# Will this change to a Trainium2 kernel pass its check?

The kernel runs 4 model parts in a row (lintf, samvit, mingru, tinystar) on the 8 cores of one Trainium2 chip. It is written with Tile and Bass and kept as a source tree under src/, which a build step joins into one file. The check builds it, runs it in the instruction-level simulator with the race detector on, and compares the outputs with a reference. The source before the change passes.

## The change

~~~diff
--- a/src/lintf/second.py
+++ b/src/lintf/second.py
@@ -2,15 +2,18 @@
 from src.common.kit import OP, P
 from src.lintf import plan
 from src.lintf.config import EPS, HT, KT, N, WIDTH
-def output(k, s, half, mixed):
+def projected(k, s, half, mixed=None):
     b = plan.REST[half]
-    x, mix, x2, x2b = k.t["lin_x"], k.t["lin_mix"], k.t["lin_x2"], k.t["lin_x2b"]
+    x, mix = k.t["lin_x"], k.t["lin_mix"]
     residual = lambda m: (x[:, m * P : (m + 1) * P], k.t["ident"][:, half * N : half * N + N])
     w = mm.column_blocks([k.w["lin_wo"]], KT)
     out, m = project.project(k, s, b["out"], w, lambda kt: mix[:, kt, :], KT, KT, N, "lintf_b_o", residual, ready=lambda kt: [mixed])
     mm.idle(k, s, half, b["norm"][0])
-    xb, xf = project.split_sum(k, s, "lin", out, b["out"], [m])
-    s.holds(x, mix, x2, x2b, k.t["ident"], k.t["vec_lintf"], k.slot_of["lin_wo"])
+    s.holds(x, mix, k.t["ident"], k.t["vec_lintf"], k.slot_of["lin_wo"], k.banks[b["out"]])
+    return out, m
+def output(k, s, half, out, m):
+    xb, xf = project.split_sum(k, s, "lin", out, plan.REST[half]["out"], [m])
+    s.holds(k.t["lin_x2"], k.t["lin_x2b"])
     return xf, xb
 def normed(k, s, half, xf, xb):
     b, x2, x2b = plan.REST[half], k.t["lin_x2"], k.t["lin_x2b"]
--- a/src/mingru/plan.py
+++ b/src/mingru/plan.py
@@ -32,4 +32,5 @@
 F, U, Y = 4, 5, 6
 OUT, NORM = 7, (None, 0)
 GATE, UP, DOWN, ROWS, IDLE = 1, 2, 3, 4, 5
+TURN = (4, 5, 6, 7)
 
--- a/src/mingru/second.py
+++ b/src/mingru/second.py
@@ -3,29 +3,39 @@
 from src.common.kit import ACT, OP, P
 from src.mingru import plan
 from src.mingru.config import CT, EPS, HT, KT, N, WIDTH
-def attend(k, s):
+def attend(k, s, turner):
     z, own, x2, x2b = (k.t["min_" + n] for n in ("z", "own", "x2", "x2b"))
     residual = lambda m: (k.t["ident"][:], own[:, m, :])
     w = lambda kt, m: k.w["min_wo"][:, kt, m * P : (m + 1) * P]
     out, m = project.project(k, s, plan.OUT, w, lambda kt: z[:, kt, :], CT, KT, N, "mingru_b_o", residual, late=True)
+    turner.turn(2)
     xb, xf = project.split_sum(k, s, "min", out, plan.OUT, [m])
-    idle = (4, 5, plan.IDLE)
-    norm.feature_norm(k, s, "min", x2[:], x2b[:], k.t["min_hm"], range(KT), WIDTH, EPS, "mingru_g_m", None, plan.NORM, (xf, xb), idle)
+    marks = norm.squares(k, s, "min", x2[:], x2b[:], range(KT), WIDTH, None, plan.NORM, (xf, xb), (0, 0, 0))
+    turner.turn(1)
+    ready = norm.normalize(k, s, "min", x2[:], k.t["min_hm"], range(KT), WIDTH, EPS, "mingru_g_m", None, plan.NORM, marks)
     tables.use(k, "silu")
     s.holds(z, own, x2, x2b, *(k.t["min_" + n] for n in ("sq", "t", "rstd", "hm")), k.slot_of["min_wo"])
     s.holds(*(k.t[n] for n in ("ident", "ones", EPS, "vec_mingru", "cols_mingru")))
-def mlp(k, s):
+    return xf, ready
+def mlp(k, s, xf, ready, turner):
     h, act, hid, x2, y = (k.t["min_" + n] for n in ("hm", "act", "hid", "x2", "y"))
     outs, marks = [bank(k, b, [P, HT, N]) for b in (plan.GATE, plan.UP)], []
     for out, name in zip(outs, ("gate", "up")):
         w = mm.column_blocks([k.w[f"min_{name}{i}"] for i in range(3)], KT)
-        marks.append(mm.chain(s.pe, ((out[:, m, :], w(kt, m), h[:, kt, :]) for m in range(HT) for kt in range(KT))))
+        marks.append(mm.chain(s.pe, ((out[:, m, :], w(kt, m), h[:, kt, :]) for m in range(HT) for kt in range(KT)), after=ready[:1]))
+    turner.copy(s.dve.tensor_copy)
+    turner.copy(s.act.copy)
+    turner.copy(s.dve.tensor_copy)
+    turner.turn(3)
     m = s.act.activation(act[:], outs[0], ACT.Silu, after=[marks[0]], last=[k.banks[plan.GATE]])
     m = s.dve.tensor_tensor(hid[:], outs[1], act[:], OP.mult, after=[marks[1], m], last=[k.banks[plan.UP]])
+    turner.copy(s.act.copy)
+    turner.copy(s.act.copy)
+    turner.copy(s.dve.tensor_copy)
     out = bank(k, plan.DOWN, [P, KT, N])
     w = mm.row_blocks([k.w["min_down0"], k.w["min_down1"]], 8)
     m = mm.chain(s.pe, mm.features(lambda m: out[:, m, :], w, lambda kt: hid[:, kt, :], range(HT), range(KT)), after=[m])
-    m = s.dve.tensor_tensor(y[:], out, x2[:], OP.add, after=[m], last=[k.banks[plan.DOWN]])
+    m = s.dve.tensor_tensor(y[:], out, x2[:], OP.add, after=[xf, m], last=[k.banks[plan.DOWN]])
     s.holds(h, act, hid, x2, y, *(k.slot_of[f"min_{n}"] for n in ("gate0", "gate1", "gate2", "down0", "down1")))
     return m
 
--- a/src/mingru/stats.py
+++ b/src/mingru/stats.py
@@ -6,10 +6,11 @@
 def half_bias(k, s, cols):
     s.dve.tensor_scalar(k.t["min_halfb"][:], vectors.column(k, "mingru_b_f"), 1.5, 0.5, OP.add, OP.mult, after=[cols])
     s.holds(k.t["min_halfb"], k.t["cols_mingru"])
-def normed(k, s, m):
+def normed(k, s, m, between):
     x, sq, rs, sh, xg = k.t["sam_y"][:, 0:KT, :], k.t["min_ssq"], k.t["min_srs"], k.t["min_sh"], k.t["min_sxg"]
     g = s.dve.tensor_tensor(xg[:], x, vectors.spread(k, "mingru_g_a", 0, KT, 64), OP.mult, after=[m])
     m = s.act.activation(sq[:], x, ACT.Square, after=[m])
+    between()
     var = bank(k, plan.STATS, [P, 64])
     m = mm.chain(s.pe, ((var, k.t["ones"][:], sq[:, kt, :]) for kt in range(KT)), after=[m])
     m = norm.inverse_root(k, s, rs[:], var, 1.0 / WIDTH, EPS, [m], last=[k.banks[plan.STATS]])
--- a/src/schedule.py
+++ b/src/schedule.py
@@ -65,7 +65,7 @@
         vectors.columns(k, s, "lintf", 2)
     k.filler = sam_bias.filler(k)
     with section(k, "lin_attend1") as s:
-        x2 = lin_second.output(k, s, 1, mix.mixed(k, s, 1, mix.state(k, s)))
+        x2 = lin_second.output(k, s, 1, *lin_second.projected(k, s, 1, mix.mixed(k, s, 1, mix.state(k, s))))
         ready = lin_second.normed(k, s, 1, *x2)
         tables.use(k, "gelu")
         ring = Ring(*lin_plan.REST[1]["ring"])
@@ -77,12 +77,9 @@
 def first_half_mixed(k):
     with section(k, "lin_mixed0") as s:
         mix.mixed(k, s, 0)
-def first_half_output(k):
-    with section(k, "lin_output0") as s:
-        lin_second.output(k, s, 0, None)
-def first_half_norm(k, first):
+def first_half_norm(k):
     with section(k, "lin_norm0") as s:
-        lin_second.norm_piece(k, s, 0, first)
+        lin_second.normed(k, s, 0, None, None)
 def first_half_mlp(k):
     with section(k, "lin_mlp0") as s:
         ring = Ring(*lin_plan.REST[0]["ring"])
@@ -124,8 +121,6 @@
     take(1, "flag_sums")
     with section(k, "sam_own") as s:
         sam_second.own(k, s)
-    first_half_output(k)
-    first_half_norm(k, True)
     tables.use(k, "ln_exp")
 def mingru(k, take):
     with section(k, "sam_finish") as s:
@@ -133,19 +128,18 @@
     exchange.all_gather(k, "x", k.t["min_x"][:], k.t["sam_y"][:, 0:4, :].rearrange(FLAT), "R p c -> S p R c")
     with section(k, "min_stats") as s:
         s.raises(k.t["flag_normed"], s.dve)
-        stats.normed(k, s, None)
+        between = []
+        stats.normed(k, s, None, lambda: between.extend(lin_second.projected(k, s, 0)))
     exchange.all_gather(k, "normed", k.t["min_h"][:], k.t["min_sh"][:].rearrange(FLAT), "R p c -> S p R c")
     take(2, "flag_normed", pause=1.5)
-    first_half_norm(k, False)
+    with section(k, "lin_output0") as s:
+        lin_second.output(k, s, 0, between[0], None)
+    first_half_norm(k)
     tables.use(k, "silu")
-    with section(k, "tin_pair_keys") as s:
-        tin_keys.pair_keys(k, s)
-    with section(k, "tin_turn") as s:
-        tin_keys.turn(k, s, range(6))
     with section(k, "tin_cols") as s:
         vectors.columns(k, s, "tinystar", 4)
     with section(k, "sam_rows") as s:
-        rows.to_rows(k, s, k.t["sam_y"], k.t["sam_rows"][:], sam_plan.ROWS, copy=s.dve.tensor_copy)
+        rows.to_rows(k, s, k.t["sam_y"], k.t["sam_rows"][:], sam_plan.ROWS)
         s.holds(k.t["sam_y"], k.t["sam_rows"], k.t["ident"])
     with section(k, "min_gates") as s:
         s.raises(k.t["flag_z"], s.dve)
@@ -155,6 +149,8 @@
     take(6, "flag_z")
     with section(k, "min_own") as s:
         own.run(k, s)
+    with section(k, "tin_pair_keys") as s:
+        tin_keys.pair_keys(k, s)
     first_half_mlp(k)
     outputs.send(k, "y1")
     outputs.send(k, "y0", 0)
@@ -162,10 +158,9 @@
     take(2)
     outputs.store(k, "y1")
     outputs.store(k, "y0")
-    with section(k, "min_attend") as s:
-        min_second.attend(k, s)
-    with section(k, "min_mlp") as s:
-        min_second.mlp(k, s)
+    with section(k, "min_last") as s:
+        turner = tin_keys.Turner(k, s, min_plan.TURN)
+        min_second.mlp(k, s, *min_second.attend(k, s, turner), turner)
     tables.use(k, "ln_exp")
 def tinystar(k, take):
     with section(k, "tin_attention") as s:
--- a/src/tinystar/keys.py
+++ b/src/tinystar/keys.py
@@ -27,18 +27,22 @@
     tail = pair_up(k, s, "tin_k", k.slot_of["lin_wk"])
     for a in (0, 64):
         s.dve.tensor_copy(tail[:, :, a : a + 64], k.w["tin_k_tail"])
-def turn(k, s, pairs):
-    main, tail, kt, tt = k.w["tin_k2"], k.w["tin_k2_tail"], k.t["tin_kt"], k.t["tin_tt"]
-    ring = Ring(*plan.TURN)
-    for c in pairs:
-        b, credit = ring.take()
-        ps = bank(k, b, [P, 6, P], BF)
-        tiles = [(ps[:, j, :], main[:, c, j].rearrange("p a e -> p (a e)")) for j in range(MAIN)] + [(ps[:, MAIN, :], tail[:, c, :])]
-        m = mm.transposes(s.pe, tiles, k.t["ident"][:], after=credit)
-        copy = (s.dve.tensor_copy, s.act.copy)[c % 3 == 1]
-        copy(kt[:, c], ps[:, 0:MAIN], after=[m])
-        ring.free(b, copy(tt[:, c], ps[:, MAIN]))
-    s.holds(kt, tt, k.t["ident"], k.slot_of["lin_wk"], *(k.banks[b] for b in plan.TURN))
+class Turner:
+    def __init__(self, k, s, banks):
+        self.k, self.s, self.ring, self.next, self.turned = k, s, Ring(*banks), 0, []
+        s.holds(k.t["tin_kt"], k.t["tin_tt"], k.t["ident"], k.slot_of["lin_wk"], *(k.banks[b] for b in banks))
+    def turn(self, n):
+        k, main, tail = self.k, self.k.w["tin_k2"], self.k.w["tin_k2_tail"]
+        for c in range(self.next, self.next + n):
+            b, credit = self.ring.take()
+            ps = bank(k, b, [P, 6, P], BF)
+            tiles = [(ps[:, j, :], main[:, c, j].rearrange("p a e -> p (a e)")) for j in range(MAIN)] + [(ps[:, MAIN, :], tail[:, c, :])]
+            self.turned.append((c, b, ps, mm.transposes(self.s.pe, tiles, k.t["ident"][:], after=credit)))
+        self.next += n
+    def copy(self, copy):
+        c, b, ps, m = self.turned.pop(0)
+        copy(self.k.t["tin_kt"][:, c], ps[:, 0:MAIN], after=[m])
+        self.ring.free(b, copy(self.k.t["tin_tt"][:, c], ps[:, MAIN]))
 def pair_values(k, s):
     tail = pair_up(k, s, "tin_v", k.slot_of["tin_k"])
     m = s.dve.memset(tail, 0.0)
--- a/src/tinystar/plan.py
+++ b/src/tinystar/plan.py
@@ -35,7 +35,6 @@
     ("odd", "tin_y", [P, 6, 12], BF),
     ("recv", "tin_rows", [96, 768], BF),
 ]
-TURN = (1, 2)
 NORM_A = (0, 1)
 Q, SWAP, KN, VN = 2, 3, 4, 0
 S, MAX = (5, 6, 7), 1
~~~

## Review

The diff moves the tinystar key turning and the first-half output of lintf into later sections of src/schedule.py, and moves tin_pair_keys past min_own. The hunks of src/schedule.py leave out the lines between them. Which sections and calls stand in run and lintf, and in what order?

~~~text
$ cat -n src/schedule.py | sed -n '20,99p'
20	from src.samvit import project_in
21	from src.samvit import second as sam_second
22	from src.tinystar import attention as tin_attention
23	from src.tinystar import keys as tin_keys
24	from src.tinystar import loads as tin_loads
25	from src.tinystar import plan as tin_plan
26	from src.tinystar import queries
27	from src.tinystar import second as tin_second
28	SLOTS = 16
29	FLAT = "p a b -> p (a b)"
30	ORDER = [*range(16), 6, 7, 8, 9, 1, 11, 12, 13, 14, 0, 2]
31	PLANS = (consts.PLAN, vectors.PLAN, lin_plan.TENSORS, sam_plan.TENSORS, min_plan.TENSORS, tin_plan.TENSORS)
32	def run(tc, ins, outs):
33	    with ExitStack() as es:
34	        k = Kit(tc, ins, outs)
35	        es.enter_context(arena.placed(k, PLANS, SLOTS, min_plan.APART))
36	        k.gathers = outputs.gathers(k)
37	        es.enter_context(exchange.opened(k, k.gathers))
38	        es.enter_context(tc.manual_schedule())
39	        groups = [*lin_loads.loads(ins), *sam_loads.loads(ins), *min_loads.loads(ins), *tin_loads.loads(ins)]
40	        groups[15:15] = [tin_loads.past(ins, "k")]
41	        groups[24:24] = [tin_loads.past(ins, "v")]
42	        take = Stream(k, groups, ORDER).take
43	        setup.first(k, take)
44	        lintf(k, take)
45	        samvit(k, take)
46	        mingru(k, take)
47	        tinystar(k, take)
48	def warm(k, n, b):
49	    with section(k, "warm") as s:
50	        mm.idle(k, s, n, b)
51	def lintf(k, take):
52	    with section(k, "lin_in") as s:
53	        s.raises(k.t["flag_state"], s.act, s.dve)
54	        state.run(k, s, norm_in.run(k, s, norm_in.stats(k, s)))
55	    exchange.all_gather(k, "state", k.t["lin_parts"][:], k.t["lin_part"][:].rearrange(FLAT), "R p c -> S p R c")
56	    take(7, "flag_state", pause=1.5)
57	    with section(k, "lin_q") as s:
58	        query.run(k, s)
59	    with section(k, "sam_bias_in") as s:
60	        sam_bias.prepare(k, s)
61	    vectors.load(k, "samvit", k.pool)
62	    vectors.load(k, "mingru", k.pool)
63	    setup.zeros(k)
64	    with section(k, "cols_lintf") as s:
65	        vectors.columns(k, s, "lintf", 2)
66	    k.filler = sam_bias.filler(k)
67	    with section(k, "lin_attend1") as s:
68	        x2 = lin_second.output(k, s, 1, mix.mixed(k, s, 1, mix.state(k, s)))
69	        ready = lin_second.normed(k, s, 1, *x2)
70	        tables.use(k, "gelu")
71	        ring = Ring(*lin_plan.REST[1]["ring"])
72	        sam_bias.collect(k, s, ring)
73	        lin_second.down(k, s, ring, 1, x2[0], lin_second.up(k, s, ring, ready))
74	    tables.use(k, "ln_exp")
75	    with section(k, "cols_samvit") as s:
76	        vectors.columns(k, s, "samvit", 3)
77	def first_half_mixed(k):
78	    with section(k, "lin_mixed0") as s:
79	        mix.mixed(k, s, 0)
80	def first_half_output(k):
81	    with section(k, "lin_output0") as s:
82	        lin_second.output(k, s, 0, None)
83	def first_half_norm(k, first):
84	    with section(k, "lin_norm0") as s:
85	        lin_second.norm_piece(k, s, 0, first)
86	def first_half_mlp(k):
87	    with section(k, "lin_mlp0") as s:
88	        ring = Ring(*lin_plan.REST[0]["ring"])
89	        marks = lin_second.up(k, s, ring)
90	        tables.use(k, "ln_exp")
91	        m = lin_second.down(k, s, ring, 0, None, marks)
92	        rows.to_rows(k, s, k.t["lin_y0"], k.t["lin_rows0"][:], lin_plan.REST[0]["rows"], [m])
93	        s.holds(k.t["lin_rows0"])
94	def samvit(k, take):
95	    with section(k, "sam_norm") as s:
96	        project_in.normed(k, s)
97	    with section(k, "sam_k") as s:
98	        s.raises(k.t["flag_k"], s.act)
99	        project_in.keys(k, s)
~~~

The lines showed the order of run and lintf: groups holds weight groups, lines 40 to 42 insert two past groups and hand them with ORDER to Stream, whose take is passed on. They did not show samvit beyond line 99 or mingru. Which sections, take counts and calls stand around the moved calls there?

~~~text
$ cat -n src/schedule.py | sed -n '100,179p'
100	    exchange.pair_swap(k, "k", [(k.t["sam_k"][:, 1], k.t["sam_k"][:, 0])])
101	    take(7, "flag_k")
102	    with section(k, "sam_v") as s:
103	        project_in.values(k, s)
104	    exchange.pair_swap(k, "v", [(k.t["sam_v"][64:128, :], k.t["sam_v"][0:64, :])])
105	    with section(k, "sam_q") as s:
106	        project_in.queries(k, s)
107	        rows.to_rows(k, s, k.t["lin_y1"], k.t["lin_rows1"][:], lin_plan.REST[1]["rows"])
108	        s.holds(k.t["lin_rows1"], k.t["lin_y1"])
109	    outputs.send(k, "y0", 1)
110	    vectors.load(k, "tinystar", k.pool)
111	    first_half_mixed(k)
112	    with section(k, "sam_attention") as s:
113	        sam_second.attend(k, s, sam_attention.run(k, s))
114	    exchange.pair_swap(k, "hidden_in", [(k.t["sam_hp"][:], k.t["sam_ho"][:])])
115	    tables.use(k, "gelu")
116	    with section(k, "sam_up_own") as s:
117	        sam_second.up(k, s, "o")
118	    with section(k, "min_cols") as s:
119	        stats.half_bias(k, s, vectors.columns(k, s, "mingru", 0))
120	    with section(k, "sam_sums") as s:
121	        s.raises(k.t["flag_sums"], s.act)
122	        sam_second.sums(k, s)
123	    exchange.pair_swap(k, "sums", [(k.t["sam_recv"][:], k.t["sam_send"][:])])
124	    take(1, "flag_sums")
125	    with section(k, "sam_own") as s:
126	        sam_second.own(k, s)
127	    first_half_output(k)
128	    first_half_norm(k, True)
129	    tables.use(k, "ln_exp")
130	def mingru(k, take):
131	    with section(k, "sam_finish") as s:
132	        sam_second.finish(k, s, 4)
133	    exchange.all_gather(k, "x", k.t["min_x"][:], k.t["sam_y"][:, 0:4, :].rearrange(FLAT), "R p c -> S p R c")
134	    with section(k, "min_stats") as s:
135	        s.raises(k.t["flag_normed"], s.dve)
136	        stats.normed(k, s, None)
137	    exchange.all_gather(k, "normed", k.t["min_h"][:], k.t["min_sh"][:].rearrange(FLAT), "R p c -> S p R c")
138	    take(2, "flag_normed", pause=1.5)
139	    first_half_norm(k, False)
140	    tables.use(k, "silu")
141	    with section(k, "tin_pair_keys") as s:
142	        tin_keys.pair_keys(k, s)
143	    with section(k, "tin_turn") as s:
144	        tin_keys.turn(k, s, range(6))
145	    with section(k, "tin_cols") as s:
146	        vectors.columns(k, s, "tinystar", 4)
147	    with section(k, "sam_rows") as s:
148	        rows.to_rows(k, s, k.t["sam_y"], k.t["sam_rows"][:], sam_plan.ROWS, copy=s.dve.tensor_copy)
149	        s.holds(k.t["sam_y"], k.t["sam_rows"], k.t["ident"])
150	    with section(k, "min_gates") as s:
151	        s.raises(k.t["flag_z"], s.dve)
152	        gates.run(k, s)
153	    tables.use(k, "gelu")
154	    exchange.all_to_all(k, "z", k.t["min_z"][:], k.t["min_zs"][:].rearrange(FLAT), "R p (S c) -> S p R c")
155	    take(6, "flag_z")
156	    with section(k, "min_own") as s:
157	        own.run(k, s)
158	    first_half_mlp(k)
159	    outputs.send(k, "y1")
160	    outputs.send(k, "y0", 0)
161	    warm(k, 4, 3)
162	    take(2)
163	    outputs.store(k, "y1")
164	    outputs.store(k, "y0")
165	    with section(k, "min_attend") as s:
166	        min_second.attend(k, s)
167	    with section(k, "min_mlp") as s:
168	        min_second.mlp(k, s)
169	    tables.use(k, "ln_exp")
170	def tinystar(k, take):
171	    with section(k, "tin_attention") as s:
172	        ready = queries.normed(k, s)
173	        q = queries.spread_heads(k, s, ready)
174	        mk, mv = queries.new_key_value(k, s)
175	        less = tin_attention.maxima(k, s, q, mk)
176	        paired = tin_keys.pair_values(k, s)
177	        p = tin_attention.probabilities(k, s, less)
178	        tin_second.attend(k, s, tin_attention.values(k, s, p, mv, paired))
179	    tables.use(k, "gelu")
~~~

Line 155 showed take(6) standing between the old place of tin_pair_keys and the new one, lines 155 and 162 showed take(6) and take(2) standing between the old place of tin_turn and the turning in min_last, and mingru and tinystar lie open to line 179. take comes from Stream in line 42. How does src/common/stream.py bind a group to a slot, and what does a reload of a slot wait for?

~~~text
$ cat -n src/common/stream.py | sed -n '1,60p'
1	from math import prod
2	from src.common.arena import SLOT
3	from src.common.kit import P
4	RUN = 1024
5	SEMS = 4
6	PATTERNS = {1: ("p (a) -> p a",), 2: ("p (a b) -> p a b",), 3: ("p (a b c) -> p a b c",)}
7	def whole(src, *shape):
8	    return [(lambda v: v, src)], shape
9	def strips(run, src, *shape):
10	    n = shape[-1]
11	    return [(lambda v, c=c: v[:, :, c : min(c + run, n)], src[:, :, c : min(c + run, n)]) for c in range(0, n, run)], shape
12	def cols(w, lo=0, hi=None, run=RUN):
13	    hi = w.shape[1] if hi is None else hi
14	    return strips(run, w[:, lo:hi].rearrange("(k p) n -> p k n", p=P), w.shape[0] // P, hi - lo)
15	def rows(w, lo, hi, run=RUN):
16	    return strips(run, w[lo * P : hi * P, :].rearrange("(k p) n -> p k n", p=P), hi - lo, w.shape[1])
17	def side_by_side(*ws):
18	    kk, n = ws[0].shape
19	    pieces = [(lambda v, i=i: v[:, :, i, :], w[:, :].rearrange("(k p) n -> p k n", p=P)) for i, w in enumerate(ws)]
20	    return pieces, (kk // P, len(ws), n)
21	class Stream:
22	    def __init__(self, k, groups, order):
23	        self.k, self.groups, self.order, self.next = k, list(groups), order, 0
24	        self.sems = [k.tc.alloc_semaphore(f"load{i}") for i in range(SEMS)]
25	        self.gates = k.tc.alloc_semaphore("gate")
26	    def load(self):
27	        k, i, group, sem = self.k, self.order[self.next], self.groups[self.next], self.sems[self.next % SEMS]
28	        slot, at, n, done = k.slots[i], 0, 0, {}
29	        with k.tc.tile_critical(name=f"load{self.next}", done=done):
30	            for name, (pieces, shape) in group:
31	                size = prod(shape)
32	                view = slot[:, at : at + size].rearrange(*PATTERNS[len(shape)], **dict(zip("abc", shape)))
33	                for select, src in pieces:
34	                    k.sp.dma_start(out=select(view), in_=src).then_inc(sem, 16)
35	                    n += 16
36	                k.w[name], k.slot_of[name] = view, slot
37	                at += size
38	            assert at <= SLOT, group
39	            done[(sem, n)] = [slot[:]]
40	        self.next += 1
41	    def gate(self, names, sent=False, pause=0):
42	        k, ts = self.k, [self.k.t[name][:] for name in names]
43	        with k.tc.tile_critical(name=f"gate{self.next}", done={(self.gates, 1): ts}):
44	            (k.sp.clobber_nop if sent else k.sp.keepalive_nop)([k.sp.lower_ap(t) for t in ts])
45	            if pause:
46	                k.sp.nop(cycle_cnt=int(pause * 1200))
47	            k.sp.nop().then_inc(self.gates, 1)
48	    def take(self, n, *names, sent=False, pause=0):
49	        if names:
50	            self.gate(names, sent, pause)
51	        for _ in range(n):
52	            self.load()
~~~

The hunk of src/tinystar/keys.py shows Turner and the removed turn, with pair_up above them, and both hold the slot of lin_wk. How does pair_up place tin_k2 and its tail, what does it read, and what does pair_keys hold when its section ends?

~~~text
$ cat -n src/tinystar/keys.py | sed -n '1,60p'
1	from src.common import mm
2	from src.common.arena import bank
3	from src.common.kit import BF, OP, P
4	from src.common.ring import Ring
5	from src.tinystar import plan
6	from src.tinystar.config import FAR, MAIN, PAIRS
7	def masks(k, s):
8	    m = k.t["tin_masks"]
9	    view = m[:].rearrange("p i (c a h) -> p i c a h", c=PAIRS, a=2)
10	    z = s.pool.memset(m[:], 0.0)
11	    s.pool.memset(view[0:64, 0, :, 1, :], FAR, after=[z])
12	    s.pool.memset(view[64:128, 0, :, 0, :], FAR)
13	    by_seq = m[:, 1].rearrange("p (b h) -> p b h", h=12)
14	    s.pool.affine_select(by_seq, by_seq, [[-1, 12], [0, 12]], OP.is_equal, FAR, base=0, channel_multiplier=1)
15	    for name in ("q", "kn", "vn"):
16	        s.pool.memset(k.t["tin_" + name][:], 0.0)
17	    s.holds(m, *(k.t["tin_" + n] for n in ("q", "kn", "vn")))
18	def pair_up(k, s, name, slot):
19	    main = k.w[name].rearrange("p (c a) (j e) -> p c a j e", a=2, e=64)
20	    dst = slot[:, 0:3840].rearrange("p (c j a e) -> p c j a e", c=PAIRS, j=MAIN, a=2)
21	    for a in range(2):
22	        s.dve.tensor_copy(dst[:, :, :, a, :], main[:, :, a])
23	    k.w[name + "2"], k.w[name + "2_tail"] = dst, slot[:, 3840:4608].rearrange("p (c e) -> p c e", c=PAIRS)
24	    s.holds(slot, k.slot_of[name])
25	    return k.w[name + "2_tail"]
26	def pair_keys(k, s):
27	    tail = pair_up(k, s, "tin_k", k.slot_of["lin_wk"])
28	    for a in (0, 64):
29	        s.dve.tensor_copy(tail[:, :, a : a + 64], k.w["tin_k_tail"])
30	def turn(k, s, pairs):
31	    main, tail, kt, tt = k.w["tin_k2"], k.w["tin_k2_tail"], k.t["tin_kt"], k.t["tin_tt"]
32	    ring = Ring(*plan.TURN)
33	    for c in pairs:
34	        b, credit = ring.take()
35	        ps = bank(k, b, [P, 6, P], BF)
36	        tiles = [(ps[:, j, :], main[:, c, j].rearrange("p a e -> p (a e)")) for j in range(MAIN)] + [(ps[:, MAIN, :], tail[:, c, :])]
37	        m = mm.transposes(s.pe, tiles, k.t["ident"][:], after=credit)
38	        copy = (s.dve.tensor_copy, s.act.copy)[c % 3 == 1]
39	        copy(kt[:, c], ps[:, 0:MAIN], after=[m])
40	        ring.free(b, copy(tt[:, c], ps[:, MAIN]))
41	    s.holds(kt, tt, k.t["ident"], k.slot_of["lin_wk"], *(k.banks[b] for b in plan.TURN))
42	def pair_values(k, s):
43	    tail = pair_up(k, s, "tin_v", k.slot_of["tin_k"])
44	    m = s.dve.memset(tail, 0.0)
45	    for a in (0, 64):
46	        last = s.dve.tensor_copy(tail[a : a + 64, :, a : a + 64], k.w["tin_v_tail"][a : a + 64], after=[m])
47	    return last
~~~

Stream.load lines 27 to 37 showed that load number next fills slot ORDER[next] and rebinds slot_of, and keys.py lines 18 to 29 that pair_keys writes columns 0 to 4608 of the slot of lin_wk from tin_k and tin_k_tail. Hazards to check: take(6) or take(2) may reload that slot or the slot of tin_k; banks 4 to 7 of TURN; the guard of tin_kt and tin_tt. Which groups, in order, does the loads list of lintf hold?

~~~text
$ grep -rnE '\b(cols|rows|whole|strips|side_by_side|past|own|group)\(|"(lin|sam|min|tin)_[a-z0-9_]*", |take\(|return|lin_wk|SLOT\b|for .* in .*range' src/lintf/loads.py
3:    yield [("lin_wk", cols(ins["lintf_w_k"])), ("lin_wv", cols(ins["lintf_w_v"]))]
4:    yield [("lin_wq", cols(ins["lintf_w_q"])), ("lin_wo", cols(ins["lintf_w_o"]))]
5:    for i in range(2):
6:        yield [(f"lin_up{i}", cols(ins["lintf_w_mup"], i * 1024, i * 1024 + 1024))]
7:    for i in range(2):
8:        yield [(f"lin_down{i}", rows(ins["lintf_w_mdown"], i * 8, i * 8 + 8))]
~~~

These lines cover the loads of lintf alone. The hunk of src/tinystar/keys.py names the tiles tin_kt and tin_tt and the slot of lin_wk. Where do the slot names lin_wk, tin_k and tin_v, the tiles tin_kt and tin_tt, the bank plan names OUT, NORM, STATS and TURN, and the calls of take appear in src/?

~~~text
$ grep -rnE 'lin_wk|tin_k[t"_]|"kt"|"tt"|tin_tt|tin_v|lin_x2|"x2b?"|^REST|STATS|TURN|^OUT|^NORM|take\(' src
src/tinystar/plan.py:3:    ("keys", "tin_kt", [P, 6, 5, P], BF),
src/tinystar/plan.py:4:    ("keys", "tin_tt", [P, 6, P], BF),
src/tinystar/plan.py:8:    ("keys", "tin_vn", [P, P], BF),
src/tinystar/plan.py:38:TURN = (1, 2)
src/tinystar/plan.py:39:NORM_A = (0, 1)
src/tinystar/plan.py:43:OUT, NORM_M = 4, (5, 6)
src/tinystar/attention.py:8:    kt, tt, q, kn, mask = (k.t["tin_" + n] for n in ("kt", "tt", "q", "kn", "masks"))
src/tinystar/attention.py:47:    s.holds(p, *(k.t["tin_" + n] for n in ("kt", "tt", "q", "kn", "masks")), *(k.banks[b] for b in plan.S))
src/tinystar/attention.py:51:    main, tail = k.w["tin_v2"], k.w["tin_v2_tail"]
src/tinystar/attention.py:71:    s.holds(vn, rinv, mix, tmp, p, k.t["ones"], k.t["swap"], k.slot_of["tin_k"], *(k.banks[b] for b in (plan.MIX, plan.ACROSS)))
src/tinystar/keys.py:27:    tail = pair_up(k, s, "tin_k", k.slot_of["lin_wk"])
src/tinystar/keys.py:29:        s.dve.tensor_copy(tail[:, :, a : a + 64], k.w["tin_k_tail"])
src/tinystar/keys.py:31:    main, tail, kt, tt = k.w["tin_k2"], k.w["tin_k2_tail"], k.t["tin_kt"], k.t["tin_tt"]
src/tinystar/keys.py:32:    ring = Ring(*plan.TURN)
src/tinystar/keys.py:34:        b, credit = ring.take()
src/tinystar/keys.py:41:    s.holds(kt, tt, k.t["ident"], k.slot_of["lin_wk"], *(k.banks[b] for b in plan.TURN))
src/tinystar/keys.py:43:    tail = pair_up(k, s, "tin_v", k.slot_of["tin_k"])
src/tinystar/keys.py:46:        last = s.dve.tensor_copy(tail[a : a + 64, :, a : a + 64], k.w["tin_v_tail"][a : a + 64], after=[m])
src/tinystar/second.py:8:    y, mix, x2, x2b, hn = k.t["min_y"], *(k.t["tin_" + n] for n in ("mix", "x2", "x2b", "hn"))
src/samvit/plan.py:41:NORM_A, K, V, Q = (4, 5), 6, (7, 4), 5
src/samvit/plan.py:43:OUT, NORM_M = 2, (3, 0)
src/schedule.py:56:    take(7, "flag_state", pause=1.5)
src/schedule.py:101:    take(7, "flag_k")
src/schedule.py:124:    take(1, "flag_sums")
src/schedule.py:138:    take(2, "flag_normed", pause=1.5)
src/schedule.py:155:    take(6, "flag_z")
src/schedule.py:162:    take(2)
src/common/stream.py:48:    def take(self, n, *names, sent=False, pause=0):
src/common/gelu.py:7:        ms, (b, credit) = range(lo, min(lo + per, hts)), ring.take()
src/common/gelu.py:18:        ms, (b, credit) = range(lo, lo + per), ring.take()
src/common/ring.py:4:    def take(self):
src/setup.py:14:    take(1)
src/setup.py:16:    take(1)
src/mingru/stats.py:13:    var = bank(k, plan.STATS, [P, 64])
src/mingru/stats.py:15:    m = norm.inverse_root(k, s, rs[:], var, 1.0 / WIDTH, EPS, [m], last=[k.banks[plan.STATS]])
src/mingru/plan.py:30:APART = [(("lin_x2", "lin_hn", "lin_hid", "lin_y0"), ("min_own", "min_zs")), (("lin_x2", "lin_hn"), ("min_th", "min_feed", "min_side", "min_keep", "min_shut", "min_trail"))]
src/mingru/plan.py:31:STATS = 3
src/mingru/plan.py:33:OUT, NORM = 7, (None, 0)
src/mingru/second.py:7:    z, own, x2, x2b = (k.t["min_" + n] for n in ("z", "own", "x2", "x2b"))
src/mingru/second.py:18:    h, act, hid, x2, y = (k.t["min_" + n] for n in ("hm", "act", "hid", "x2", "y"))
(53 lines in all)
~~~

Line 3 of src/lintf/loads.py showed lin_wk in load 0, so slot 0; setup lines 14 and 16 plus 7, 7, 1, 2 and 6 make 25, so line 162 reloads ORDER[25], slot 0, before Turner reads it. The file list of tile names stayed incomplete (53 lines). How do SLOT, slots, placed and bank in src/common/arena.py make tiles, and who shares bytes?

~~~text
$ cat -n src/common/arena.py | sed -n '1,70p'
1	from contextlib import contextmanager
2	from src.common.kit import BF, F32, P
3	PRIVATE = ("const", "recv", "keys")
4	SHARED = ("even", "odd")
5	SLOT = 4608
6	def size_of(shape, dtype):
7	    n = 4 if dtype == F32 else 2
8	    for s in shape[1:]:
9	        n *= s
10	    return (n + 31) // 32 * 32
11	def layout(plans, slots):
12	    end = {r: 0 for r in PRIVATE + SHARED}
13	    spots = {}
14	    for plan in plans:
15	        at = {r: end[r] if r in PRIVATE else 0 for r in end}
16	        for region, name, shape, dtype, *over in plan:
17	            assert name not in spots, name
18	            if over:
19	                spots[name] = spots[over[0]]
20	                continue
21	            spots[name] = (region, at[region])
22	            at[region] += size_of(shape, dtype)
23	        for r in end:
24	            end[r] = max(end[r], at[r])
25	    base, total = {}, slots * SLOT * 2
26	    for r in PRIVATE + SHARED:
27	        base[r], total = total, total + end[r]
28	    return {name: base[region] + at for name, (region, at) in spots.items()}, total
29	def check_apart(plans, spots, apart):
30	    size = {name: size_of(shape, dtype) for plan in plans for _, name, shape, dtype, *_ in plan}
31	    for ones, others in apart:
32	        for a in ones:
33	            for b in others:
34	                assert spots[a] + size[a] <= spots[b] or spots[b] + size[b] <= spots[a], (a, b)
35	@contextmanager
36	def placed(k, plans, slots, apart=()):
37	    nc = k.nc
38	    spots, total = layout(plans, slots)
39	    check_apart(plans, spots, apart)
40	    with nc.sbuf_tensor("arena", [P, total // 2], BF) as arena:
41	        base = nc.lookup_mloc(arena).addr
42	        for plan in plans:
43	            for _, name, shape, dtype, *_ in plan:
44	                k.t[name] = nc.alloc_sbuf_tensor_at(name, list(shape), dtype, offset=base + spots[name])
45	        k.slots = [nc.alloc_sbuf_tensor_at(f"slot{i}", [P, SLOT], BF, offset=base + i * SLOT * 2) for i in range(slots)]
46	        k.banks = [nc.alloc_psum_tensor(f"bank{i}", [P, 512], F32) for i in range(8)]
47	        yield
48	def bank(k, i, shape, dtype=F32, base=0):
49	    n = 1
50	    for s in shape[1:]:
51	        n *= s
52	    ap = k.banks[i][:, :]
53	    if dtype == BF:
54	        ap = ap.bitcast(BF)
55	    ap = ap[base : base + shape[0], 0:n]
56	    if len(shape) == 3:
57	        ap = ap.rearrange("p (a b) -> p a b", a=shape[1])
58	    return ap
~~~

Lines 11 to 28 of arena.py showed even and odd regions starting at zero again for each plan, so lintf and mingru tiles can share bytes; slots are fixed tensors. The call at line 127 of the old order read lin_x and lin_mix earlier than min_stats does now. What regions do the lintf and mingru plans give lin_x and the tiles of min_stats?

~~~text
$ grep -rnE '"(even|odd)", "(lin|min)_|^REST|"out"|"norm"|^STATS|^OUT|^GATE|^    [01]: dict|"recv", "min_' src
src/tinystar/plan.py:43:OUT, NORM_M = 4, (5, 6)
src/samvit/plan.py:32:    ("odd", "min_xt", [P, 4, 320], BF, "sam_x2"),
src/samvit/plan.py:38:    ("odd", "lin_rows0", [64, 512], BF, "sam_pt"),
src/samvit/plan.py:43:OUT, NORM_M = 2, (3, 0)
src/mingru/plan.py:3:    ("recv", "min_h", [P, 8, 256], BF),
src/mingru/plan.py:4:    ("recv", "min_x", [P, 8, 256], BF),
src/mingru/plan.py:5:    ("odd", "min_sh", [P, 4, 64], BF),
src/mingru/plan.py:6:    ("odd", "min_srs", [P, 64], F32),
src/mingru/plan.py:7:    ("recv", "min_z", [P, 8, 40], BF),
src/mingru/plan.py:8:    ("odd", "min_ssq", [P, 4, 64], BF),
src/mingru/plan.py:9:    ("odd", "min_sxg", [P, 4, 64], F32),
src/mingru/plan.py:10:    ("even", "min_own", [P, 4, 40], BF),
src/mingru/plan.py:12:    ("even", "min_th", [P, 320], F32),
src/mingru/plan.py:13:    ("even", "min_feed", [P, 320], F32),
src/mingru/plan.py:14:    ("even", "min_side", [P, 320], F32),
src/mingru/plan.py:15:    ("even", "min_keep", [P, 320], F32),
src/mingru/plan.py:16:    ("even", "min_shut", [P, 320], F32),
src/mingru/plan.py:17:    ("even", "min_trail", [P, 320], F32),
src/mingru/plan.py:18:    ("even", "min_zs", [P, 8, 40], BF),
src/mingru/plan.py:19:    ("even", "min_x2", [P, 4, 40], F32),
src/mingru/plan.py:20:    ("even", "min_x2b", [P, 4, 40], BF),
src/mingru/plan.py:21:    ("even", "min_sq", [P, 4, 40], BF),
src/mingru/plan.py:22:    ("even", "min_t", [P, 4, 40], F32),
src/mingru/plan.py:23:    ("even", "min_rstd", [P, 40], F32),
src/mingru/plan.py:24:    ("even", "min_hm", [P, 4, 40], BF),
src/mingru/plan.py:25:    ("even", "min_act", [P, 12, 40], F32, "min_th"),
src/mingru/plan.py:26:    ("even", "min_hid", [P, 12, 40], BF, "min_keep"),
src/mingru/plan.py:27:    ("even", "min_y", [P, 4, 40], BF),
src/mingru/plan.py:28:    ("even", "min_rows", [40, 512], BF),
src/mingru/plan.py:31:STATS = 3
src/mingru/plan.py:33:OUT, NORM = 7, (None, 0)
src/mingru/plan.py:34:GATE, UP, DOWN, ROWS, IDLE = 1, 2, 3, 4, 5
src/lintf/mix.py:24:    mm.idle(k, s, 3 * half, b["out"])
src/lintf/plan.py:3:    ("even", "lin_x", [P, 512], BF),
src/lintf/plan.py:4:    ("even", "lin_st", [P, 6], F32),
src/lintf/plan.py:5:    ("even", "lin_mv", [P, 2], F32),
src/lintf/plan.py:6:    ("even", "lin_rs", [P, 1], F32),
src/lintf/plan.py:7:    ("even", "lin_xn", [P, 512], BF),
src/lintf/plan.py:8:    ("even", "lin_h", [P, 4, P], BF),
src/lintf/plan.py:9:    ("even", "lin_min", [P, 512], F32),
(70 lines in all)
~~~

Mingru plan lines 3 to 9 put min_sh, min_srs, min_ssq and min_sxg in odd and lintf plan line 3 puts lin_x in even, so the later read of lin_x meets no bytes of min_stats; lin_mix and the banks of REST were not shown. What wraps a section, where are squares, normalize and split_sum defined, and which groups fill the last loads?

~~~text
$ grep -rnE 'def (section|holds|raises|squares|normalize|split_sum|past|norm_piece)|tile_critical|REST|"out": |dict\(out|"lin_mix"|yield .*"(min|tin)_|self\.held|return \[\("tin|f"tin_' src
src/tinystar/loads.py:6:def past(ins, c):
src/tinystar/loads.py:8:    return [(f"tin_{c}", main), (f"tin_{c}_tail", tail)]
src/tinystar/loads.py:10:    yield [("tin_wq", cols(ins["tinystar_w_q"]))]
src/tinystar/loads.py:11:    yield [("tin_wkk", side_by_side(ins["tinystar_w_k"], ins["tinystar_w_k"])), ("tin_wv", cols(ins["tinystar_w_v"]))]
src/tinystar/loads.py:12:    yield [("tin_wo", cols(ins["tinystar_w_o"]))]
src/tinystar/loads.py:13:    yield [("tin_up0", cols(ins["tinystar_w_up"])), ("tin_down0", rows(ins["tinystar_w_down"], 0, 3))]
src/schedule.py:71:        ring = Ring(*lin_plan.REST[1]["ring"])
src/schedule.py:88:        ring = Ring(*lin_plan.REST[0]["ring"])
src/schedule.py:92:        rows.to_rows(k, s, k.t["lin_y0"], k.t["lin_rows0"][:], lin_plan.REST[0]["rows"], [m])
src/schedule.py:107:        rows.to_rows(k, s, k.t["lin_y1"], k.t["lin_rows1"][:], lin_plan.REST[1]["rows"])
src/common/norm.py:16:def squares(k, s, tag, x, xb, kts, width, shift, banks, after, idle=(0, 0, 0)):
src/common/norm.py:31:def normalize(k, s, tag, x, h, kts, width, eps, gain, shift, banks, after=(None, None)):
src/common/section.py:26:        self.done, self.held, self.flags = {}, [], []
src/common/section.py:29:    def holds(self, *tensors):
src/common/section.py:30:        self.held += [t[:] for t in tensors]
src/common/section.py:31:    def raises(self, flag, *lanes):
src/common/section.py:38:                self.done.setdefault((lane.sem, lane.n), []).extend(self.held)
src/common/section.py:42:def section(k, name):
src/common/section.py:44:    with k.tc.tile_critical(name=name, done=s.done):
src/common/stream.py:29:        with k.tc.tile_critical(name=f"load{self.next}", done=done):
src/common/stream.py:43:        with k.tc.tile_critical(name=f"gate{self.next}", done={(self.gates, 1): ts}):
src/common/project.py:14:def split_sum(k, s, tag, out, b, after):
src/common/vectors.py:17:    with k.tc.tile_critical(name=f"vec_{layer}", done=done):
src/mingru/loads.py:3:    yield [("min_w3", side_by_side(*(ins["mingru_w_" + c] for c in "yuf")))]
src/mingru/loads.py:4:    yield [("min_wo", rows(ins["mingru_w_o"], 0, 8))]
src/mingru/loads.py:7:        yield [(f"min_gate{i}", cols(ins["mingru_w_mgate"], *at)), (f"min_up{i}", cols(ins["mingru_w_mup"], *at))]
src/mingru/loads.py:8:    yield [("min_down0", rows(ins["mingru_w_mdown"], 0, 8))]
src/mingru/loads.py:9:    yield [("min_down1", rows(ins["mingru_w_mdown"], 8, 12))]
src/lintf/mix.py:16:    b = plan.REST[half]
src/lintf/mix.py:17:    q, qk, r, mix = k.t["lin_q"], k.t["lin_qk"], k.t["lin_r"], k.t["lin_mix"]
src/lintf/query.py:15:    mm.idle(k, s, 7, plan.REST[1]["num"])
src/lintf/plan.py:19:    ("even", "lin_mix", [P, 4, 64], BF),
src/lintf/plan.py:33:REST = {
src/lintf/second.py:6:    b = plan.REST[half]
src/lintf/second.py:7:    x, mix, x2, x2b = k.t["lin_x"], k.t["lin_mix"], k.t["lin_x2"], k.t["lin_x2b"]
src/lintf/second.py:16:    b, x2, x2b = plan.REST[half], k.t["lin_x2"], k.t["lin_x2b"]
src/lintf/second.py:21:def norm_piece(k, s, half, first):
src/lintf/second.py:22:    b, x2, n = plan.REST[half], k.t["lin_x2"], "lin"
~~~

Lines 10 to 13 of src/tinystar/loads.py end the groups with tin_wo and then tin_up0 with tin_down0, so load 25 likely puts tin_wo in slot 0; lines of REST were not shown beyond its start. Whether Turner meets the load unordered depends on section.py. How does a section wait for a load, an earlier section and its own lanes?

~~~text
$ cat -n src/common/section.py | sed -n '1,60p'
1	from contextlib import contextmanager
2	NAMES = ("pe", "act", "dve", "pool")
3	class Lane:
4	    def __init__(self, name, engine, sem, done):
5	        self.engine, self.sem, self.done, self.n, self.passed = engine, sem, done, 0, {}
6	        self.serial = name == "pool"
7	    def wait(self, *marks):
8	        for lane, n in sorted(filter(None, marks), key=lambda m: m[0] is not self):
9	            if self.passed.get(id(lane), 0) < n:
10	                self.engine.wait_ge(lane.sem, n)
11	                self.passed[id(lane)] = n
12	    def count(self, inst, last=()):
13	        inst.then_inc(self.sem, 1)
14	        self.n += 1
15	        if last:
16	            self.done.setdefault((self.sem, self.n), []).extend(t[:] for t in last)
17	        return self, self.n
18	    def __getattr__(self, name):
19	        call = getattr(self.engine, name)
20	        def counted(*args, after=(), last=(), **kw):
21	            self.wait(*after, (self, self.n) if self.serial else None)
22	            return self.count(call(*args, **kw), last)
23	        return counted
24	class Section:
25	    def __init__(self, k):
26	        self.done, self.held, self.flags = {}, [], []
27	        self.lanes = [Lane(n, getattr(k, n), k.sems[n], self.done) for n in NAMES]
28	        self.pe, self.act, self.dve, self.pool = self.lanes
29	    def holds(self, *tensors):
30	        self.held += [t[:] for t in tensors]
31	    def raises(self, flag, *lanes):
32	        for lane in lanes:
33	            lane.engine.clobber_nop([lane.engine.lower_ap(flag[:])])
34	        self.flags += [(lane, flag) for lane in lanes]
35	    def close(self):
36	        for lane in self.lanes:
37	            if lane.n:
38	                self.done.setdefault((lane.sem, lane.n), []).extend(self.held)
39	        for lane, flag in self.flags:
40	            self.done.setdefault((lane.sem, lane.n), []).append(flag[:])
41	@contextmanager
42	def section(k, name):
43	    s = Section(k)
44	    with k.tc.tile_critical(name=name, done=s.done):
45	        yield s
46	        s.close()
~~~

section.py lines 15 to 23 and 35 to 46 showed that inside a section the lanes wait on explicit marks, and pool also on its own previous count, while close lists the held tiles in done at the last count of each lane used; so min_last must carry attend's results to mlp by marks. In the diff's mlp the gate and up chains wait on ready[:1], and the last add waits on xf too. What marks does normalize return, and do they cover all of min_hm and the copies of x2?

~~~text
$ cat -n src/common/norm.py | sed -n '1,62p'
1	from src.common import mm, vectors
2	from src.common.arena import bank
3	from src.common.kit import ACT, OP, P
4	def spread(ap, n, m):
5	    return ap.unsqueeze(1).broadcast_to([P, n, m])
6	def inverse_root(k, s, out, var, scale, eps, after, last=()):
7	    m = s.act.activation(out, var, ACT.Ln, bias=k.t[eps][:], scale=scale, after=after, last=last)
8	    return s.act.activation(out, out, ACT.Exp, scale=-0.5, after=[m])
9	def reciprocal(k, s, out, in_, eps, after, last=()):
10	    m = s.act.activation(out, in_, ACT.Ln, bias=k.t[eps][:] if eps else 0.0, after=after, last=last)
11	    return s.act.activation(out, out, ACT.Exp, scale=-1.0, after=[m])
12	def affine(s, who, out, in_, g, b, after):
13	    if who == "act":
14	        return s.act.activation(out, in_, ACT.Identity, bias=b, scale=g, after=after)
15	    return s.dve.tensor_scalar(out, in_, g, b, OP.mult, OP.add, after=after)
16	def squares(k, s, tag, x, xb, kts, width, shift, banks, after, idle=(0, 0, 0)):
17	    _, nd, n = x.shape
18	    sq, src, m = k.t[f"{tag}_sq"], x, after[0]
19	    if shift is not None:
20	        tot = bank(k, banks[0], [P, n])
21	        m = mm.chain(s.pe, ((tot, k.t["ones"][:], xb[:, kt, :]) for kt in kts), after=[after[1]])
22	        src = k.t[f"{tag}_c"][:]
23	        m = s.dve.scalar_tensor_tensor(src, spread(tot, nd, n), -1.0 / width, x, OP.mult, OP.add, after=[m, after[0]], last=[k.banks[banks[0]]])
24	    mm.idle(k, s, idle[0], banks[1])
25	    centred = m
26	    m = s.act.activation(sq[:], src, ACT.Square, after=[m])
27	    var = bank(k, banks[1], [P, n])
28	    m = mm.chain(s.pe, ((var, k.t["ones"][:], sq[:, kt, :]) for kt in kts), after=[m], last=[sq])
29	    mm.idle(k, s, idle[1], idle[2])
30	    return centred, m
31	def normalize(k, s, tag, x, h, kts, width, eps, gain, shift, banks, after=(None, None)):
32	    _, nd, n = x.shape
33	    nk = len(kts)
34	    t, rstd, src = k.t[f"{tag}_t"], k.t[f"{tag}_rstd"], x if shift is None else k.t[f"{tag}_c"][:]
35	    for lo, hi in ((0, nd), (nd, nk)):
36	        if hi > lo:
37	            g = s.dve.tensor_tensor(t[:, lo:hi, :], src[:, kts[lo] : kts[lo] + hi - lo, :], vectors.spread(k, gain, lo, hi, n), OP.mult, after=[after[0]])
38	    m = inverse_root(k, s, rstd[:], bank(k, banks[1], [P, n]), 1.0 / width, eps, [after[1]], last=[k.banks[banks[1]]])
39	    out = h if shift is None else t
40	    m = s.dve.tensor_tensor(out[:, 0:nk, :], t[:, 0:nk, :], spread(rstd[:], nk, n), OP.mult, after=[g, m])
41	    if shift is not None:
42	        m = s.dve.tensor_tensor(h[:, 0:nk, :], t[:, 0:nk, :], vectors.spread(k, shift, 0, nk, n), OP.add, after=[m])
43	    return [m] * nk
44	def feature_norm(k, s, tag, x, xb, h, kts, width, eps, gain, shift, banks, after, idle=(0, 0, 0)):
45	    marks = squares(k, s, tag, x, xb, kts, width, shift, banks, after, idle)
46	    return normalize(k, s, tag, x, h, kts, width, eps, gain, shift, banks, marks)
~~~

norm.py line 43 showed one mark repeated for each feature tile, taken from the write of min_hm, so ready[:1] covers min_hm; it hangs on xf, while xb is unused without a shift. Turner's third turn opens with bank 7, which attend also uses. Which lanes read bank 7 in split_sum of src/common/project.py, and does xf cover xb?

~~~text
$ cat -n src/common/project.py | sed -n '1,40p'
1	from src.common import mm, vectors
2	from src.common.arena import bank
3	from src.common.kit import P
4	def project(k, s, b, w, x, kts, mts, n, bias, residual=None, ready=None, late=False, idle=(0, 0)):
5	    out = bank(k, b, [P, mts, n])
6	    mms = [vectors.bias_mm(k, out[:, m, :], bias, m, n) for m in range(mts)]
7	    rest = [(out[:, m, :], *residual(m)) for m in range(mts)] if residual else []
8	    product = list(mm.features(lambda m: out[:, m, :], w, x, range(kts), range(mts), ready))
9	    if idle[0]:
10	        mm.chain(s.pe, mms + rest, ends=False)
11	        mm.idle(k, s, *idle)
12	        return out, mm.chain(s.pe, product, begins=False)
13	    return out, mm.chain(s.pe, mms + (product + rest if late else rest + product))
14	def split_sum(k, s, tag, out, b, after):
15	    m = s.act.copy(k.t[f"{tag}_x2b"][:], out, after=after)
16	    return m, s.dve.tensor_copy(k.t[f"{tag}_x2"][:], out, after=[m], last=[k.banks[b]])
~~~

project.py lines 15 and 16 showed that the copy to x2 waits on the act copy to x2b, so xf covers both reads of bank 7, and ready follows xf. That hazard closes; the slot 0 hazard fires. Lines 33 on of src/lintf/plan.py were not read, so the bank of the early lintf output stays open. Does the check report wrong values?

## Verdict

1. The change moves pair_keys behind take(6) and the transposes of tin_k2 into min_last, behind take(2) at schedule.py line 162. Before, turn ran at line 144, ahead of both.
2. lin_wk is in load 0, slot 0. pair_keys writes tin_k2 into that slot (keys.py lines 20 and 27). Takes before line 162 are 1+1+7+7+1+2+6 = 25, so line 162 starts with ORDER[25] = 0. ORDER is unchanged. The group is likely tin_wo (tinystar/loads.py line 12). Turner still reads the tin_k2 view of slot 0 and transposes the new weights into tin_kt.
3. No race follows: pair_keys and Turner hold slot 0, and stream.py line 39 names the slot in done, so the load is likely ordered between them. slot0 is one fixed tensor (arena.py line 45), filled and owned throughout, so likely no bad read is reported. No cycle was seen: the load waits for pair_keys, which stands earlier.
4. Bank 7: the third turn follows the gate and up chains on pe, which wait on ready. ready follows xf, and xf follows the act copy (project.py lines 15 and 16). Closed. norm.py line 43 closes ready[:1].
5. lin_x and lin_mix are in even, the min_stats work tiles in odd. Closed between these.
6. Open: the REST bank of the early output against STATS 3. It weighs less.
7. Attention receives wrong keys, so the outputs differ from the reference.

Forecast: wrong values.

## The check

~~~text
tile_stack_lintf_samvit_mingru_tinystar.py: 50 modules, 1614 lines
Relative error of output 0 in the simulator: 2.576e-03
Relative error of output 1 in the simulator: 3.557e-03
Relative error of output 2 in the simulator: 4.569e-03
Relative error of output 3 in the simulator: 1.054e-01
E   AssertionError: relative error 1.054240e-01 > 2e-2 in output 3
E   assert 0.10542404013702268 < 0.02
1 failed
~~~

## Finding the cause

The check failed on output 3 alone, with relative error 1.054e-01 above 2e-2, which fits wrong keys from slot 0. A cure that keeps the late turning would send load 25 to another slot whose weights are spent by line 162. Which lines of src/ use slots or slot_of, and which hold lin_up and lin_down, that lie in slots 2 to 5?

~~~text
$ grep -rnE 'slot_of|\.slots|lin_up|lin_down|ORDER' src
src/tinystar/queries.py:24:    s.holds(h, qs, q, k.t["swap"], k.t["ident"], k.t["vec_tinystar"], k.slot_of["tin_wq"], k.banks[plan.SWAP])
src/tinystar/queries.py:34:    s.holds(kn, vn, k.slot_of["tin_wkk"])
src/tinystar/attention.py:71:    s.holds(vn, rinv, mix, tmp, p, k.t["ones"], k.t["swap"], k.slot_of["tin_k"], *(k.banks[b] for b in (plan.MIX, plan.ACROSS)))
src/tinystar/keys.py:24:    s.holds(slot, k.slot_of[name])
src/tinystar/keys.py:27:    tail = pair_up(k, s, "tin_k", k.slot_of["lin_wk"])
src/tinystar/keys.py:33:        s.holds(k.t["tin_kt"], k.t["tin_tt"], k.t["ident"], k.slot_of["lin_wk"], *(k.banks[b] for b in banks))
src/tinystar/keys.py:47:    tail = pair_up(k, s, "tin_v", k.slot_of["tin_k"])
src/tinystar/second.py:14:    s.holds(y, mix, x2, x2b, hn, *(k.t["tin_" + n] for n in ("sq", "c", "t", "rstd")), k.slot_of["tin_wo"])
src/tinystar/second.py:25:    s.holds(k.t["tin_hh"], hid, part, k.t["ident"], k.t["vec_tinystar"], k.slot_of["tin_up0"])
src/samvit/project_in.py:14:    s.holds(h, k.t["ident"], k.t["vec_samvit"], k.slot_of["sam_wk"])
src/samvit/project_in.py:23:    s.holds(h, k.t["ident"], k.t["vec_samvit"], k.slot_of["sam_wv"])
src/samvit/project_in.py:29:    s.holds(h, q, k.t["ident"], k.t["vec_samvit"], k.slot_of["sam_wq"], k.banks[plan.Q])
src/samvit/second.py:14:    s.holds(y, mix, x2, x2b, h, *(k.t["sam_" + n] for n in ("sq", "c", "t", "rstd")), k.slot_of["sam_wo"])
src/samvit/second.py:20:    s.holds(h, hid, k.t["ident"], k.t["vec_samvit"], k.slot_of["sam_up0"], k.slot_of["sam_up1"])
src/samvit/second.py:25:    s.holds(k.t["sam_hid" + who], k.slot_of["sam_down0"], k.slot_of["sam_down1"])
src/schedule.py:30:ORDER = [*range(16), 6, 7, 8, 9, 1, 11, 12, 13, 14, 0, 2]
src/schedule.py:42:        take = Stream(k, groups, ORDER).take
src/common/kit.py:13:        self.t, self.banks, self.w, self.slot_of, self.filler = {}, [], {}, {}, None
src/common/arena.py:45:        k.slots = [nc.alloc_sbuf_tensor_at(f"slot{i}", [P, SLOT], BF, offset=base + i * SLOT * 2) for i in range(slots)]
src/common/stream.py:28:        slot, at, n, done = k.slots[i], 0, 0, {}
src/common/stream.py:36:                k.w[name], k.slot_of[name] = view, slot
src/mingru/gates.py:11:    s.holds(h, k.slot_of["min_w3"])
src/mingru/second.py:17:    s.holds(z, own, x2, x2b, *(k.t["min_" + n] for n in ("sq", "t", "rstd", "hm")), k.slot_of["min_wo"])
src/mingru/second.py:39:    s.holds(h, act, hid, x2, y, *(k.slot_of[f"min_{n}"] for n in ("gate0", "gate1", "gate2", "down0", "down1")))
src/lintf/query.py:16:    s.holds(h, q, k.t["lin_min"], k.t["vec_lintf"], k.t["ident"], k.slot_of["lin_wq"], k.banks[plan.Q])
src/lintf/state.py:33:    s.holds(k.t["lin_h"], kk, v, part, tmp, k.t["vec_first"], k.t["ident"], k.slot_of["lin_wk"], *(k.banks[b] for b in (plan.K, plan.V, *plan.STATE)))
src/lintf/loads.py:6:        yield [(f"lin_up{i}", cols(ins["lintf_w_mup"], i * 1024, i * 1024 + 1024))]
src/lintf/loads.py:8:        yield [(f"lin_down{i}", rows(ins["lintf_w_mdown"], i * 8, i * 8 + 8))]
src/lintf/second.py:12:    s.holds(x, mix, k.t["ident"], k.t["vec_lintf"], k.slot_of["lin_wo"], k.banks[b["out"]])
src/lintf/second.py:34:    w = mm.column_blocks([k.w["lin_up0"], k.w["lin_up1"]], 8)
src/lintf/second.py:36:    s.holds(h, hid, k.t["ident"], k.t["vec_lintf"], k.slot_of["lin_up0"], k.slot_of["lin_up1"])
src/lintf/second.py:40:    w = mm.row_blocks([k.w["lin_down0"], k.w["lin_down1"]], 8)
src/lintf/second.py:43:    s.holds(hid, y, k.t["lin_x2"], k.t["ident"], k.t["vec_lintf"], k.slot_of["lin_down0"], k.slot_of["lin_down1"])
~~~

The grep showed lin_up0 and lin_up1 named in src/lintf/second.py at lines 34 and 36 and in the loads of lintf, and ORDER at schedule.py lines 30 and 42 alone; slot 3 with lin_up1 stands once in ORDER. Does sending load 25 to slot 3 bring output 3 back below 2e-2?

The message names output 3, with relative error 1.054e-01 against 2e-2. In ORDER (src/schedule.py line 30) entry 25 is 0. The takes before the take(2) behind first_half_mlp are 1+1+7+7+1+2+6 = 25 loads, so that take opens with load 25 into slot 0, likely tin_wo. pair_keys has by then written tin_k2 there, since keys.py line 27 uses the slot of lin_wk. The change moved tin_turn from ahead of take(6) into min_last, behind take(2), so Turner.turn transposes the newly loaded weights into its banks, and Turner.copy brings them to tin_kt. Held tiles order the load between writer and reader, but bring back no contents. Slot 3 holds lin_up1, whose reader up in first_half_mlp stands ahead of that take.

~~~diff
--- a/src/schedule.py
+++ b/src/schedule.py
@@ -27,7 +27,7 @@
 from src.tinystar import second as tin_second
 SLOTS = 16
 FLAT = "p a b -> p (a b)"
-ORDER = [*range(16), 6, 7, 8, 9, 1, 11, 12, 13, 14, 0, 2]
+ORDER = [*range(16), 6, 7, 8, 9, 1, 11, 12, 13, 14, 3, 2]
 PLANS = (consts.PLAN, vectors.PLAN, lin_plan.TENSORS, sam_plan.TENSORS, min_plan.TENSORS, tin_plan.TENSORS)
 def run(tc, ins, outs):
     with ExitStack() as es:
~~~

The check should pass. Slot 0 keeps tin_k2 until the last transposes in min_last, load 25 waits for lin_up1 as load 26 waits for lin_up0, and the relative error of output 3 should fall below 2e-2, likely near 5e-3. Outputs 0 to 2 should stay as printed.

~~~text
tile_stack_lintf_samvit_mingru_tinystar.py: 50 modules, 1614 lines
Relative error of output 0 in the simulator: 2.576e-03
Relative error of output 1 in the simulator: 3.557e-03
Relative error of output 2 in the simulator: 4.569e-03
Relative error of output 3 in the simulator: 5.099e-03
1 passed
~~~

## Why

In src/tinystar/keys.py, pair_keys writes tin_k2 into the slot of lin_wk, slot 0. The change moved the transposes of tin_k2 from tin_turn, ahead of take(6), into min_last, behind the take(2) at line 162 of the old src/schedule.py. Twenty-five loads precede that take(2), and entry 25 of ORDER was 0, so its first load refilled slot 0. Turner then transposed those bytes through the tin_k2 view and copied them to tin_kt. The check printed relative error 1.054e-01 for output 3; with entry 25 set to 3 as the one edit, it printed 5.099e-03 and passed. In the failing version the transposes of tin_k2 came after a load that refilled its slot; before the change they came ahead of that load, and in the passing version that load went to slot 3.

Read before the verdict: src/schedule.py:20-99, src/schedule.py:100-179, src/common/stream.py:1-60, src/tinystar/keys.py:1-60, src/common/arena.py:1-70, src/common/section.py:1-60, src/common/norm.py:1-62, src/common/project.py:1-40.
